# Will this change to a Trainium2 kernel pass its check?

The kernel runs 3 model parts in a row (bitnet, griffin, tinyllama) on the 8 cores of one Trainium2 chip. It is written with Tile and Bass and kept as a source tree under src/, which a build step joins into one file. The check builds it, runs it in the instruction-level simulator with the race detector on, and compares the outputs with a reference. The source before the change passes.

## The change

~~~diff
--- a/src/bitnet/loads.py
+++ b/src/bitnet/loads.py
@@ -10,9 +10,9 @@
         parts.append((m.cs[:, i, 0:2, :], f.ins[name][0:256, :].rearrange("(t p) e -> p t e", p=128)))
         parts.append((m.cs[0:64, i, 2, :], f.ins[name][256:320, :]))
     return [(m.cs, parts)]
-def own_columns(f, m):
-    x, sp = f.ins["bitnet_x"], f.nc.sync
-    pid, pair, half = f.ids.pid(sp), f.ids.pair(sp), f.ids.half(sp)
+def own_columns(f, m, engine):
+    x = f.ins["bitnet_x"]
+    pid, pair, half = f.ids.pid(engine), f.ids.pair(engine), f.ids.half(engine)
     own = x[:, bass.ds(pid * 256, 256)]
     parts = [(m.xo[:, 0:2, :], own[0:256, :].rearrange("(t p) c -> p t c", p=128)), (m.xo[0:64, 2, :], own[256:320, :])]
     cols = bass.ds(pair * 128 + 2048, 128)
--- a/src/common/vectors.py
+++ b/src/common/vectors.py
@@ -16,10 +16,10 @@
     COLS[_name] = len(ROWS)
     ROWS += [_name] * _count
 USED, FIRST = len(ROWS), 20
-def sources(f, name):
+def sources(f, name, engine):
     v = f.ins[name]
     if name == "bitnet_g_m":
-        pid, pair = f.ids.pid(f.nc.sync), f.ids.pair(f.nc.sync)
+        pid, pair = f.ids.pid(engine), f.ids.pair(engine)
         return [(0, 2, v[bass.ds(pid * 256, 256)].rearrange("(k p) -> k p", p=128)), (2, 1, v[bass.ds(pair * 128 + 2048, 128)].rearrange("(k p) -> k p", p=128))]
     if name == "griffin_taps":
         return [(0, 8, v[:, :].rearrange("j (k p) -> (j k) p", p=128))]
@@ -29,10 +29,10 @@
 def first_load(f):
     v = f.vectors
     return (v.first_rows, [(v.first_rows[:FIRST, :], f.ins["bitnet_g_a"][:].rearrange("(k p) -> k p", p=128))])
-def rest_loads(f, count):
+def rest_loads(f, count, engine):
     v, parts = f.vectors, []
     for name, first in COLS.items():
-        for at, n, src in sources(f, name):
+        for at, n, src in sources(f, name, engine):
             row = v.rows[first + at : first + at + n, :]
             parts.append((row.rearrange("p (a b) -> p a b", b=32) if src.shape[-1] == 32 else row, src))
     return [(v.rows, parts[i::count]) for i in range(count)]
--- a/src/schedule.py
+++ b/src/schedule.py
@@ -7,7 +7,7 @@
 from src.common import consts, tables, vectors, warm
 from src.common.exchange import Piece, Share, gather, row
 from src.common.frame import ORDERED
-from src.common.stream import HALF, THIN
+from src.common.stream import HALF, THIN, WIDE
 from src.griffin import branches, gates, prepare
 from src.griffin import down as griffin_down
 from src.griffin import gate_up as griffin_gate_up
@@ -48,16 +48,19 @@
     tiny_prepare.mask(f, e)
     lift.clear(f, m)
     down.clear_repeats(f, w)
-    f.ids.read(f.nc.gpsimd)
+    pool = f.nc.gpsimd
+    f.ids.read(pool)
+    small = vectors.rest_loads(f, 2, pool)
+    f.stream.load("vectors0", small[:1], engine=pool)
     f.ids.read(f.nc.vector)
     f.stream.load("bitnet_heads", bitnet_loads.heads(f, w))
     vectors.turn(f, True)
     lift.run(f, m, w)
+    f.stream.load("vectors1", bitnet_loads.own_columns(f, m, pool) + small[1:], engine=pool)
     f.stream.fine = True
     heads = [Piece(m.mixG0, m.mix0[:]), Piece(m.mixG1, m.mix1[:]), shared_head(m)]
     with gather(f, spreads=[m.mixG0, m.mixG1, m.mixG2, b.zG0, b.zG1, b.zG2, (b.stats, b.stats)], hops=4, spares=[m.spare[:]], local=[m.kvG]) as wire:
-        large, small = bitnet_loads.out_weights(f, w), bitnet_loads.own_columns(f, m) + vectors.rest_loads(f, 2)
-        attend.first(f, m, w, [small[0], large[0], *small[1:3], large[1], small[3]])
+        attend.first(f, m, w, bitnet_loads.out_weights(f, w))
         f.stream.load("bitnet_gate", hidden, share=HALF)
         f.stream.load("bitnet_lower", lower, share=THIN)
         spare = (f.consts.zero[:16, :8], m.spare)
@@ -96,7 +99,7 @@
         halves(wire, [g.xG1], [g.z1], "s0 h0 s1", rows[1])
         branches.run(f, g, gw)
         halves(wire, (g.uG0, g.uG1), (g.u0, g.u1), "s0 h0 s1 h1")
-    f.stream.load("keys_values", tiny_loads.keys_values(f, tw), engine=f.nc.gpsimd)
+    f.stream.load("keys_values", tiny_loads.keys_values(f, tw), engine=pool)
     warm.wait(f, "u", 2, bank=2)
 def shared_head(m):
     half = lambda x, r: x[..., TOKENS_HALF * (r % 2) : TOKENS_HALF * (r % 2 + 1)]
@@ -126,12 +129,13 @@
         griffin_mix_out.squares(f, g, 1)
         halves(wire, (g.zG0, g.zG1), (g.zz0, g.zz1), "s0 h0 s1 s2 h1", (g.statsz, g.row))
     keys, values = tiny_loads.past(f, e)
-    f.stream.load("caches", [keys] + tiny_loads.queries(f, tw) + [values], share=THIN)
+    f.stream.load("keys_queries", [keys] + tiny_loads.queries(f, tw), share=THIN)
     warm.wait(f, "z1", 2)
     back, rows = f.place("bitnet_back", hand_back.PLAN), hand_back.landing(f)
     own, last = f.place("griffin_back", griffin_back.PLAN), griffin_back.landing(f)
     with gather(f, spreads=[t.xG, (e.stats, e.stats)], shares=[g.sum1, g.sum0, b.sum2], home=[rows[:], last[128:, :]], hops=5) as wire:
         shares(wire, (b.sum2, down.sources(b, 2)))
+        f.stream.load("values", [values], engine=f.nc.gpsimd, share=4 * WIDE)
         griffin_gate_up.run(f, g, w)
         griffin_down.parts(f, g, w, 1)
         shares(wire, (g.sum1, griffin_down.sources(g, 1)))
~~~

## Review

The change moves the small loads of the first phase to the gpsimd queue, ahead of the gather, and splits the caches load. How does stream.load use engine, and which semaphores and waits does it set?

~~~text
$ cat -n src/common/stream.py | sed -n '1,80p'
1	from concourse import bass
2	from src.common.lines import Line, section
3	RING = 8
4	WIDE = 16384
5	HALF = 8192
6	THIN = 4096
7	def near_far(f, t, src, view, cols=slice(None), out=slice(None), engine=None):
8	    half, parts = src.shape[0] // 2, []
9	    for other in (False, True):
10	        rows = src[bass.ds(f.ids.die(engine or f.nc.sync, other) * half, half), cols]
11	        n = t.shape[1] // 2
12	        parts.append((t[:, n * other : n * (other + 1), out], view(rows)))
13	    return (t, parts)
14	class Stream:
15	    def __init__(self, f):
16	        self.f = f
17	        self.ring = [Line(f.tc, f"load{i}") for i in range(RING)]
18	        self.gate = Line(f.tc, "gate")
19	        self.soft = Line(f.tc, "soft")
20	        self.turn = 0
21	        self.fine = False
22	    def issue(self, s, loads, after=None, engine=None, share=WIDE):
23	        engine = engine or self.f.nc.sync
24	        if after and loads:
25	            engine.wait_ge(after[0].sem, after[1])
26	        for tensor, parts in loads:
27	            if engine is self.f.nc.gpsimd:
28	                line = self.soft
29	            else:
30	                line = self.ring[self.turn % RING]
31	                self.turn += 1
32	                if line.at:
33	                    engine.wait_ge(line.sem, line.at)
34	            for out, src in (piece for part in parts for piece in self.pieces(*part, share)):
35	                line.up(engine.dma_start(out=out, in_=src), 16)
36	            s.finish(line, line.at, tensor)
37	    def pieces(self, out, src, share):
38	        if not self.fine or len(out.shape) != 3 or out.shape[0] < 64:
39	            return [(out, src)]
40	        rows, row = out.shape[1], out.shape[0] // 16 * out.shape[2] * 2
41	        count = min(rows, max(1, round(rows * row / share)))
42	        cuts = max(1, row // share) if count == rows else 1
43	        spans, width = [slice(rows * k // count, rows * (k + 1) // count) for k in range(count)], out.shape[2] // cuts
44	        return [(out[:, span, width * c : width * (c + 1)], src[:, span, width * c : width * (c + 1)]) for span in spans for c in range(cuts)]
45	    def load(self, name, loads, engine=None, behind=(), share=WIDE):
46	        with section(self.f, name) as s:
47	            if behind:
48	                sp = self.f.nc.sync
49	                s.finish(self.gate, self.gate.up(sp.keepalive_nop([sp.lower_ap(t[:]) for t in behind])), *behind)
50	            self.issue(s, loads, engine=engine, share=share)
~~~

src/common/stream.py answers both questions. gpsimd loads all use the one line soft and skip the wait of lines 32 to 33, while the other loads rotate over 8 ring lines and wait before a line is reused in a section. Hazard so far: a soft count met by other increments. What do Line.up and section.finish do?

~~~text
$ cat -n src/common/lines.py | sed -n '1,80p'
1	from contextlib import contextmanager
2	class Line:
3	    def __init__(self, tc, name):
4	        self.sem, self.at = tc.alloc_semaphore(name), 0
5	    def up(self, inst, by=1):
6	        inst.then_inc(self.sem, by)
7	        self.at += by
8	        return self.at
9	class Section:
10	    def __init__(self):
11	        self.done = {}
12	    def finish(self, line, value, *tensors):
13	        self.done.setdefault((line.sem, value), []).extend(t[:] for t in tensors)
14	@contextmanager
15	def section(f, name):
16	    lines = f.engines + f.stream.ring + [f.stream.gate, f.stream.soft]
17	    for line in lines:
18	        line.at = 0
19	    s = Section()
20	    with f.tc.tile_critical(name=name, done=s.done):
21	        yield s
22	        for line in lines:
23	            if line.at:
24	                s.done.setdefault((line.sem, line.at), [])
~~~

Line.up adds to one semaphore and section restarts every Line at 0. The gpsimd loads share one semaphore. Which lines of src/ name gpsimd or the soft line?

~~~text
$ grep -rnE 'gpsimd|soft|pool' src
src/griffin/gates.py:31:    soft = g.soft[:].unsqueeze(2).broadcast_to([128, 2, 128])
src/griffin/gates.py:32:    n = f.dve.up(nc.vector.scalar_tensor_tensor(out=keep[:], in0=keep[:], scalar=1.0, in1=soft, op0=OP.add, op1=OP.mult))
src/griffin/gates.py:57:    s.finish(f.dve, at, u, m, keep, rest, gates, feeds, g.trail0, trail, side, g.soft)
src/griffin/plan.py:4:    "soft": ("fix", 5248, [128, 2], F32),
src/griffin/prepare.py:20:        at = f.dve.up(nc.vector.tensor_scalar(out=g.soft[:], in0=rate, scalar1=0.0, scalar2=None, op0=OP.max))
src/griffin/prepare.py:23:        at = f.dve.up(nc.vector.tensor_tensor(out=g.soft[:], in0=g.soft[:], in1=g.tmp[:], op=OP.add))
src/griffin/prepare.py:25:        f.dve.up(nc.vector.tensor_scalar(out=g.soft[:], in0=g.soft[:], scalar1=-4.0, scalar2=None, op0=OP.mult))
src/griffin/prepare.py:35:        s.finish(f.dve, f.dve.at, g.soft, g.half_r, g.half_i, g.bsum, g.tmp, f.vectors.cols)
src/schedule.py:51:    f.ids.read(f.nc.gpsimd)
src/schedule.py:99:    f.stream.load("keys_values", tiny_loads.keys_values(f, tw), engine=f.nc.gpsimd)
src/common/lines.py:16:    lines = f.engines + f.stream.ring + [f.stream.gate, f.stream.soft]
src/common/frame.py:11:        self.pe, self.act, self.dve, self.pool = (Line(tc, n) for n in ("pe", "act", "dve", "pool"))
src/common/frame.py:12:        self.engines = [self.pe, self.act, self.dve, self.pool]
src/common/stream.py:19:        self.soft = Line(f.tc, "soft")
src/common/stream.py:27:            if engine is self.f.nc.gpsimd:
src/common/stream.py:28:                line = self.soft
src/common/consts.py:20:        f.pool.up(nc.gpsimd.memset(c.ones[:], 1.0))
src/common/consts.py:21:        f.pool.up(nc.gpsimd.memset(c.causal[:], 0.0))
src/common/consts.py:22:        n = f.pool.up(nc.gpsimd.memset(c.ones32[:], 1.0))
src/common/consts.py:23:        nc.gpsimd.wait_ge(f.pool.sem, n)
src/common/consts.py:24:        f.pool.up(nc.gpsimd.affine_select(out=c.ident[:], in_=c.ones[:], pattern=[[-1, 128]], compare_op=OP.is_equal, fill=0.0, base=0, channel_multiplier=1))
src/common/consts.py:25:        f.pool.up(nc.gpsimd.affine_select(out=c.causal[:], in_=c.causal[:], pattern=[[-1, 128]], compare_op=OP.is_ge, fill=FAR, base=0, channel_multiplier=1))
src/common/consts.py:30:        s.finish(f.pool, f.pool.at, c.ident, c.ones, c.causal, c.ones32)
src/tinyllama/prepare.py:10:        n = f.pool.up(nc.gpsimd.memset(t.mask[:], 0.0))
src/tinyllama/prepare.py:13:            nc.gpsimd.wait_ge(f.pool.sem, n)
src/tinyllama/prepare.py:14:            n = f.pool.up(nc.gpsimd.affine_select(out=view, in_=view, pattern=[[-8, 24]], compare_op=OP.is_ge, fill=FAR, base=base, channel_multiplier=1))
src/tinyllama/prepare.py:15:            nc.gpsimd.wait_ge(f.pool.sem, n)
src/tinyllama/prepare.py:16:            n = f.pool.up(nc.gpsimd.affine_select(out=view, in_=view, pattern=[[8, 24]], compare_op=OP.is_ge, fill=FAR, base=7 - base, channel_multiplier=-1))
src/tinyllama/prepare.py:17:        s.finish(f.pool, n, t.mask)
src/tinyllama/loads.py:8:        parts += near_far(f, w.wkv, f.ins[name], chunks, out=slice(64 * i, 64 * i + 64), engine=f.nc.gpsimd)[1]
src/tinyllama/attend.py:4:from src.common.softmax import exps, peaks
src/tinyllama/attend.py:19:        soft = exps(f, s, groups, ready, t.peak, [t.p0, t.p1, *f.banks[4:8]])
src/tinyllama/attend.py:20:        turn(f, t, s, soft)
src/tinyllama/attend.py:35:def turn(f, t, s, soft):
src/tinyllama/attend.py:38:    for p, at, rows, softened in ((t.p0, 0, 128, soft[0]), (t.p1, 128, 64, soft[1])):
src/tinyllama/attend.py:39:        nc.tensor.wait_ge(f.act.sem, softened)
src/bitnet/down.py:13:        s.finish(f.pool, f.pool.up(f.nc.gpsimd.memset(w.wd2[:REPEATS], 0.0)), w.wd2)
src/bitnet/lift.py:34:        s.finish(f.pool, f.pool.at, m.cs, m.css, m.rs)
src/bitnet/lift.py:48:    nc.gpsimd.wait_ge(f.act.sem, f.act.at)
src/bitnet/lift.py:52:        f.pool.up(nc.gpsimd.tensor_scalar(out=m.css[:n, 0, t, :].rearrange("p (a e) -> p a e", a=2), in0=twice, scalar1=r, scalar2=None, op0=OP.mult))
(51 lines in all)
~~~

In the lines shown, only schedule.py passes gpsimd to stream.load. The change adds an engine argument to own_columns. Which tensors does own_columns write in src/bitnet/loads.py?

~~~text
$ cat -n src/bitnet/loads.py | sed -n '1,60p'
1	from concourse import bass
2	from src.bitnet.config import CHUNK_AT, REPEATS, REST_AT, SHARE, SHARED, TILES
3	from src.common.stream import near_far
4	def tokens(f, m):
5	    x = f.ins["bitnet_x"]
6	    return [(t, [(t[:n, :], x[t0 : t0 + n, :])]) for t, (t0, n) in zip((m.x0, m.x1, m.x2), TILES)]
7	def tables(f, m):
8	    parts = []
9	    for i, name in enumerate(("bitnet_cos", "bitnet_sin")):
10	        parts.append((m.cs[:, i, 0:2, :], f.ins[name][0:256, :].rearrange("(t p) e -> p t e", p=128)))
11	        parts.append((m.cs[0:64, i, 2, :], f.ins[name][256:320, :]))
12	    return [(m.cs, parts)]
13	def own_columns(f, m):
14	    x, sp = f.ins["bitnet_x"], f.nc.sync
15	    pid, pair, half = f.ids.pid(sp), f.ids.pair(sp), f.ids.half(sp)
16	    own = x[:, bass.ds(pid * 256, 256)]
17	    parts = [(m.xo[:, 0:2, :], own[0:256, :].rearrange("(t p) c -> p t c", p=128)), (m.xo[0:64, 2, :], own[256:320, :])]
18	    cols = bass.ds(pair * 128 + 2048, 128)
19	    both = [(m.xs[:, 0, :], x[bass.ds(half * 160, 128), cols]), (m.xs[0:32, 1, :], x[bass.ds(half * 160 + 128, 32), cols])]
20	    return [(m.xo, parts), (m.xs, both)]
21	def heads(f, w):
22	    die, core = f.ids.die(f.nc.sync), f.ids.pid(f.nc.sync) % 4
23	    unit = die * 5 + core + core // 3
24	    k, v, q = (f.ins[n] for n in ("bitnet_w_k", "bitnet_w_v", "bitnet_w_q"))
25	    chunks, loads = lambda rows: rows.rearrange("(k p) c -> p k c", p=128), []
26	    for i, t in enumerate((w.wkv0, w.wkv1)):
27	        rows = slice(1280 * i, 1280 * (i + 1))
28	        loads.append((t, [(t[:, :, 128 * j : 128 * (j + 1)], chunks(x[rows, bass.ds(unit // 2 * 128, 128)])) for j, x in enumerate((k, v))]))
29	    for i, t in enumerate((w.wq0, w.wq1)):
30	        loads.append((t, [(t[:], chunks(q[1280 * i : 1280 * (i + 1), bass.ds(unit * 256, 256)]))]))
31	    return loads + [(w.wqs, [(w.wqs[:], chunks(q[:, bass.ds(die * 1280 + core // 2 * 128 + 256 * SHARED, 128)]))])]
32	def out_weights(f, w):
33	    src, loads = f.ins["bitnet_w_o"], []
34	    pid, pair = f.ids.pid(f.nc.sync), f.ids.pair(f.nc.sync)
35	    for s, t in enumerate((w.wo0, w.wo1)):
36	        view = lambda rows, s=s: rows.rearrange("(u s p) c -> s p u c", s=2, p=128)[s]
37	        loads.append((t, [part for cols, out in ((bass.ds(pid * 256, 256), slice(0, 256)), (bass.ds(pair * 128 + 2048, 128), slice(256, 384)))
38	                          for part in near_far(f, t, src, view, cols, out)[1]]))
39	    return loads
40	def gate_weights(f, w):
41	    loads, gate, up = [], f.ins["bitnet_w_gate"], f.ins["bitnet_w_up"]
42	    for j, (a, b) in enumerate(((w.wg0, w.wu0), (w.wg1, w.wu1), (w.wg2, w.wu2))):
43	        rows = slice(0, 2048) if j < 2 else slice(2048, 2560)
44	        view = (lambda r: r.rearrange("(r j p) c -> j p r c", j=2, p=128)[j]) if j < 2 else (lambda r: r.rearrange("(r p) c -> p r c", p=128))
45	        part = lambda t, src, cols, out: near_far(f, t, src[rows, :], view, cols, out)[1]
46	        loads += [(a, part(a, gate, slice(None), slice(0, SHARE)) + part(a, up, slice(REST_AT, None), slice(SHARE, None))), (b, part(b, up, slice(0, REST_AT), slice(None)))]
47	    return loads
48	def down_weights(f, w):
49	    src, loads = f.ins["bitnet_w_down"], []
50	    for j, t in enumerate((w.wd0, w.wd1, w.wd2, w.wd3)):
51	        skip = REPEATS if j == 2 else 0
52	        rows = slice(CHUNK_AT[j] + skip, CHUNK_AT[j] + 128) if j < 3 else slice(REST_AT, SHARE)
53	        out = t[skip : skip + rows.stop - rows.start, :]
54	        loads.append((t, [tuple(x.rearrange("p (a c) -> p a c", c=512) for x in (out, src[rows, :]))]))
55	    return loads
~~~

vectors0 and vectors1 are both on soft and write parts of rows, and counts restart per section. Is there a documentation page on critical sections, their done semaphores and gpsimd DMA?

~~~text
$ grep -rnE 'done=|[Ss]oftware DGE|swdge|SWDGE|DMA ring|descriptor ring|tile_critical' docs
(library or docs, not printed)
~~~

docs/trainium-docs/engines/05-dma-engines.md, line 152, states that with two DMAs in flight on one semaphore a wait for the count of the first can pass before its data has fully landed; lines 169 to 180 state that Pool keeps its own count for the semaphores of software DMAs. Which lines of the page on Tile speak of done and of critical sections?

~~~text
$ grep -rnE 'done=|Critical sections|`done`|critical section|SWDGE|software.DGE|collective\(' docs/trainium-docs/programming-models/02-tile.md
(library or docs, not printed)
~~~

Only software DMAs change soft here according to stream.py lines 27 to 35. The Tile page treats critical sections, counts from entry and sharing of a semaphore from line 116 on. What does it say of two sections in flight on one semaphore?

~~~text
$ cat -n docs/trainium-docs/programming-models/02-tile.md | sed -n '134,186p'
(library or docs, not printed)
~~~

Tile page line 157: an increment of a listed semaphore is held back until the section before has made its full count (line 174 excepts increments from other cores), so the DMAs of vectors1 are kept behind those of vectors0. Inside vectors1 the tiles xo, xs and rows get three different soft values with all DMAs in flight. Which lines read xo, xs and rows?

~~~text
$ grep -rnE 'm\.xo|m\.xs|v\.rows|turn_own|\.runs|"values"' src
src/schedule.py:71:        lift.turn_own(f, m)
src/common/vectors.py:36:            row = v.rows[first + at : first + at + n, :]
src/common/vectors.py:38:    return [(v.rows, parts[i::count]) for i in range(count)]
src/common/vectors.py:41:    rows, cols, n = (v.first_rows, v.first_cols, FIRST) if first else (v.rows, v.cols, USED)
src/tinyllama/loads.py:4:    return [(x, [(x[:], f.ins[f"tinyllama_{n}_past"][:, 0].rearrange("b (p j) e -> p b (j e)", j=5))]) for n, x in (("k", t.k), ("v", t.runs))]
src/tinyllama/attend.py:23:        n = f.dve.up(f.nc.vector.tensor_copy(out=t.v[:, j], in_=t.runs[:, :, 64 * j : 64 * (j + 1)]))
src/tinyllama/attend.py:24:    s.finish(f.dve, n, t.v, t.runs)
src/bitnet/lift.py:64:def turn_own(f, m):
src/bitnet/lift.py:67:    with section(f, "bitnet_turn_own") as s:
src/bitnet/lift.py:70:                nc.tensor.transpose(view[:, 320 * j + t0 : 320 * j + t0 + n], m.xo[:n, t, 128 * j : 128 * (j + 1)], f.consts.ident[:n, :n])
src/bitnet/lift.py:72:            inst = nc.tensor.transpose(view[:, 640 + 128 * t : 640 + 128 * t + n], m.xs[:n, t, :], f.consts.ident[:n, :n])
src/bitnet/lift.py:75:        s.finish(f.pe, f.pe.at, m.xo, m.xs, f.consts.ident)
src/bitnet/loads.py:17:    parts = [(m.xo[:, 0:2, :], own[0:256, :].rearrange("(t p) c -> p t c", p=128)), (m.xo[0:64, 2, :], own[256:320, :])]
src/bitnet/loads.py:19:    both = [(m.xs[:, 0, :], x[bass.ds(half * 160, 128), cols]), (m.xs[0:32, 1, :], x[bass.ds(half * 160 + 128, 32), cols])]
src/bitnet/loads.py:20:    return [(m.xo, parts), (m.xs, both)]
~~~

Do the readers of xo and xs in src/bitnet/lift.py wait for an intermediate value of soft, or does anything make them wait for the total of vectors1?

~~~text
$ cat -n src/bitnet/lift.py | sed -n '28,105p'
28	                freed.append(f.dve.up(inst))
29	        project_kv(f, m, w, freed)
30	        scale_tables(f, m)
31	        s.finish(f.pe, f.pe.at, *x, c.ident, w.wkv0, w.wkv1, f.banks[3], f.banks[6], m.hT)
32	        s.finish(f.act, f.act.at, m.junk, m.ss, m.rs, c.eps, *x)
33	        s.finish(f.dve, f.dve.at, m.hT, f.vectors.first_cols, *f.banks[:3])
34	        s.finish(f.pool, f.pool.at, m.cs, m.css, m.rs)
35	def clear(f, m):
36	    with section(f, "bitnet_clear") as s:
37	        s.finish(f.dve, f.dve.up(f.nc.vector.memset(m.ss[:], 1.0)), m.ss)
38	        s.finish(f.dve, f.dve.up(f.nc.vector.memset(tokens(m.kv)[64:, 2, :], 0.0)), m.kv)
39	def squares(f, m, x):
40	    nc = f.nc
41	    for t, (_, n) in enumerate(TILES):
42	        if t:
43	            nc.scalar.wait_ge(f.act.sem, f.act.at)
44	        f.act.up(nc.scalar.activation(out=m.junk[:n, :], in_=x[t][:n, :], func=ACT.Square, accum_out=m.ss[:n, t : t + 1]))
45	    inverse_root(f, m.rs[:], m.ss[:], WIDTH)
46	def scale_tables(f, m):
47	    nc = f.nc
48	    nc.gpsimd.wait_ge(f.act.sem, f.act.at)
49	    for t, (_, n) in enumerate(TILES):
50	        r = m.rs[:n, t : t + 1]
51	        twice = m.cs[:n, 0, t, :].unsqueeze(1).broadcast_to([n, 2, 64])
52	        f.pool.up(nc.gpsimd.tensor_scalar(out=m.css[:n, 0, t, :].rearrange("p (a e) -> p a e", a=2), in0=twice, scalar1=r, scalar2=None, op0=OP.mult))
53	        f.pool.up(nc.gpsimd.tensor_scalar(out=m.css[:n, 1, t, 64:], in0=m.cs[:n, 1, t, :], scalar1=r, scalar2=None, op0=OP.mult))
54	        f.pool.up(nc.gpsimd.tensor_scalar(out=m.css[:n, 1, t, :64], in0=m.cs[:n, 1, t, :], scalar1=r, scalar2=-1.0, op0=OP.mult, op1=OP.mult))
55	def project_kv(f, m, w, freed):
56	    nc = f.nc
57	    for j in (0, 1):
58	        for k in range(20):
59	            if j == 0 and k in (0, 8, 16):
60	                nc.tensor.wait_ge(f.dve.sem, freed[6 + k // 8])
61	            t = (w.wkv0, w.wkv1)[k // 10]
62	            inst = nc.tensor.matmul(f.banks[3 + 3 * j][:, :320], lhsT=t[:, k % 10, 128 * j : 128 * (j + 1)], rhs=m.hT[:, k, :], start=k == 0, stop=k == 19)
63	        f.pe.up(inst)
64	def turn_own(f, m):
65	    nc = f.nc
66	    view = narrow(f.banks[5], 800)
67	    with section(f, "bitnet_turn_own") as s:
68	        for j in (0, 1):
69	            for t, (t0, n) in enumerate(TILES):
70	                nc.tensor.transpose(view[:, 320 * j + t0 : 320 * j + t0 + n], m.xo[:n, t, 128 * j : 128 * (j + 1)], f.consts.ident[:n, :n])
71	        for t, n in ((0, 128), (1, 32)):
72	            inst = nc.tensor.transpose(view[:, 640 + 128 * t : 640 + 128 * t + n], m.xs[:n, t, :], f.consts.ident[:n, :n])
73	        nc.scalar.wait_ge(f.pe.sem, f.pe.up(inst))
74	        f.act.up(nc.scalar.copy(out=m.xT[:], in_=view))
75	        s.finish(f.pe, f.pe.at, m.xo, m.xs, f.consts.ident)
76	        s.finish(f.act, f.act.at, m.xT, f.banks[5])
~~~

lift.py lines 68 to 75: the PE transposes read xo and then xs with no wait for rows in the body. The docs grep gave line 152 of the engine page: such an intermediate wait can pass before the first DMA has fully landed. What do the simulator sources say of a race on a semaphore?

~~~text
$ grep -rnE '[Ss]emaphore race|semaphore_race|SemaphoreRace|racy wait|race_detect|RaceDetect' lib/concourse
(library or docs, not printed)
~~~

race_detector.pyi line 42 lists a SemaphoreRace, but its rule was not printed. Line 152 of docs/trainium-docs/engines/05-dma-engines.md was cut off in the grep. What does it say in full on two DMAs in flight on one semaphore, and is there an exception for one queue?

~~~text
$ cat -n docs/trainium-docs/engines/05-dma-engines.md | sed -n '145,156p'
(library or docs, not printed)
~~~

Line 152 makes no exception for one queue. The rule of SemaphoreRace was not read. Does the check stop on a soft wait that different DMAs of vectors1 can meet?

## Verdict

1. The change sends rest_loads, own_columns and the values load through gpsimd. stream.py lines 27 to 28 put these on the one semaphore soft.
2. Before, each entry of the list of loads took the next ring line, and lines 30 to 33 waited before a line was reused, so a tensor's value was met by its own DMAs.
3. Now vectors1 issues xo (2 DMAs), xs (2 DMAs) and every second part of rest_loads for rows without a wait between them. Line 36 lists xo at 32, xs at 64 and rows at a higher value of soft.
4. lift.turn_own (lift.py lines 68 to 72) reads xo, then xs, on PE with no wait of its own. Tile adds soft >= entry + 32 for xo. The increments of xs and rows can meet that while xo is in flight; the engine page, line 152, makes no exception for one queue. This weighs most and fires: semaphore race.
5. vectors0 against vectors1: Tile holds back this core's increments of soft in vectors1 until vectors0 has made its full count (Tile page line 157), and vectors0 has one tensor. Closed.
6. Soft takes the DMAs of gpsimd loads alone, per stream.py lines 27 to 35. Closed.

Forecast: semaphore race.

## The check

~~~text
tile_stack_bitnet_griffin_tinyllama.py: 45 modules, 1935 lines
E   concourse.bass_interp.WorkerRaceCondition: Worker process crashed during simulation: 1 (exit code 1), 2 (exit code 1), 3 (exit code 1), 4 (exit code 1), 5 (exit code 1), 7 (exit code 1), 8 (exit code 1)
E   Worker 1 raised bass_rust.SemaphoreRace: PE (I-3976) waits for semaphore $114 soft >= 144, which can be met by Pool (I-600) (incremented it to 128), Pool (I-601) (incremented it to 144) and also by Pool (I-609) (incremented it to 272), Pool (I-610) (incremented it to 288): on hardware the wait may pass after either.
E   (The other workers' errors are in this exception's `raised`, and on stderr.)
1 failed
~~~

## Finding the cause

The check confirms the semaphore race on soft: PE waits for at least 144 with increments to 272 and 288 also in reach. Do the other crashed workers name the same wait, or does check.log show a second kind of failure?

~~~text
$ grep -rnE 'Race|waits for semaphore|[Dd]eadlock|[Uu]ninit|[Ww]arn' check.log
29:bass_rust.SemaphoreRace: PE (I-3976) waits for semaphore $114 soft >= 144, which can be met by Pool (I-600) (incremented it to 128), Pool (I-601) (incremented it to 144) and also by Pool (I-609) (incremented it to 272), Pool (I-610) (incremented it to 288): on hardware the wait may pass after either.
43:bass_rust.SemaphoreRace: PE (I-3976) waits for semaphore $114 soft >= 144, which can be met by Pool (I-600) (incremented it to 128), Pool (I-601) (incremented it to 144) and also by Pool (I-609) (incremented it to 272), Pool (I-610) (incremented it to 288): on hardware the wait may pass after either.
57:bass_rust.SemaphoreRace: PE (I-3976) waits for semaphore $114 soft >= 144, which can be met by Pool (I-600) (incremented it to 128), Pool (I-601) (incremented it to 144) and also by Pool (I-609) (incremented it to 272), Pool (I-610) (incremented it to 288): on hardware the wait may pass after either.
71:bass_rust.SemaphoreRace: PE (I-3976) waits for semaphore $114 soft >= 144, which can be met by Pool (I-600) (incremented it to 128), Pool (I-601) (incremented it to 144) and also by Pool (I-609) (incremented it to 272), Pool (I-610) (incremented it to 288): on hardware the wait may pass after either.
85:bass_rust.SemaphoreRace: PE (I-3976) waits for semaphore $114 soft >= 144, which can be met by Pool (I-600) (incremented it to 128), Pool (I-601) (incremented it to 144) and also by Pool (I-609) (incremented it to 272), Pool (I-610) (incremented it to 288): on hardware the wait may pass after either.
99:bass_rust.SemaphoreRace: PE (I-3976) waits for semaphore $114 soft >= 144, which can be met by Pool (I-600) (incremented it to 128), Pool (I-601) (incremented it to 144) and also by Pool (I-609) (incremented it to 272), Pool (I-610) (incremented it to 288): on hardware the wait may pass after either.
113:bass_rust.SemaphoreRace: PE (I-3976) waits for semaphore $114 soft >= 144, which can be met by Pool (I-600) (incremented it to 128), Pool (I-601) (incremented it to 144) and also by Pool (I-609) (incremented it to 272), Pool (I-610) (incremented it to 288): on hardware the wait may pass after either.
127:E   concourse.bass_interp.WorkerRaceCondition: Worker process crashed during simulation: 1 (exit code 1), 2 (exit code 1), 3 (exit code 1), 4 (exit code 1), 5 (exit code 1), 7 (exit code 1), 8 (exit code 1)
128:E   Worker 1 raised bass_rust.SemaphoreRace: PE (I-3976) waits for semaphore $114 soft >= 144, which can be met by Pool (I-600) (incremented it to 128), Pool (I-601) (incremented it to 144) and also by Pool (I-609) (incremented it to 272), Pool (I-610) (incremented it to 288): on hardware the wait may pass after ei
~~~

A cure would list the soft tensors at the total of their load. Which callers of issue and load exist in src/, so that a changed listing on gpsimd reaches no other load?

~~~text
$ grep -rnE 'stream\.(issue|load)\(|self\.issue\(' src
src/schedule.py:42:    f.stream.load("bitnet_tokens", bitnet_loads.tokens(f, m), engine=f.nc.scalar)
src/schedule.py:43:    f.stream.load("bitnet_first", [vectors.first_load(f)])
src/schedule.py:46:    f.stream.load("bitnet_tables", bitnet_loads.tables(f, m), engine=f.nc.scalar)
src/schedule.py:54:    f.stream.load("vectors0", small[:1], engine=pool)
src/schedule.py:56:    f.stream.load("bitnet_heads", bitnet_loads.heads(f, w))
src/schedule.py:59:    f.stream.load("vectors1", bitnet_loads.own_columns(f, m, pool) + small[1:], engine=pool)
src/schedule.py:64:        f.stream.load("bitnet_gate", hidden, share=HALF)
src/schedule.py:65:        f.stream.load("bitnet_lower", lower, share=THIN)
src/schedule.py:83:    f.stream.load("behind_z", griffin_loads.branches(f, gw) + griffin_hidden[:2], behind=b.zG2[:1])
src/schedule.py:91:        f.stream.load("griffin_weights", late, behind=[b.sum1], share=THIN)
src/schedule.py:102:    f.stream.load("keys_values", tiny_loads.keys_values(f, tw), engine=pool)
src/schedule.py:120:        f.stream.load("griffin_down", griffin_loads.down(f, w), share=THIN)
src/schedule.py:132:    f.stream.load("keys_queries", [keys] + tiny_loads.queries(f, tw), share=THIN)
src/schedule.py:138:        f.stream.load("values", [values], engine=f.nc.gpsimd, share=4 * WIDE)
src/schedule.py:159:    f.stream.load("behind_x3", tiny_loads.out(f, w), behind=t.xG)
src/common/stream.py:50:            self.issue(s, loads, engine=engine, share=share)
src/bitnet/attend.py:83:        f.stream.issue(s, rides, share=HALF)
~~~

All seven traces in check.log name the same PE wait on soft, and no second kind of failure is printed. The gpsimd loads are vectors0, vectors1, keys_values and values, and vectors1 alone lists several tensors. Does the kernel pass when soft tensors are listed at the total of their load?

PE (I-3976) waits for soft >= 144, which Pool DMAs I-609 (to 272) and I-610 (to 288) can also meet. vectors0 carries 7 parcels, half of the 14 parts that rest_loads builds, and ends at 7 x 16 = 112. vectors1 then issues two DMAs for xo (128, 144), two for xs (176) and 7 for rows (176 + 112 = 288) with no wait between them. src/common/stream.py line 36 lists xo at 32 from the section's entry, so the transposes of lift.turn_own wait for 112 + 32 = 144 while the later DMAs are still in flight. The change set this off by moving own_columns and the second list of rest_loads to one gpsimd load; on sync each had a ring line of its own.

~~~diff
--- a/src/common/stream.py
+++ b/src/common/stream.py
@@ -33,7 +33,10 @@
                     engine.wait_ge(line.sem, line.at)
             for out, src in (piece for part in parts for piece in self.pieces(*part, share)):
                 line.up(engine.dma_start(out=out, in_=src), 16)
-            s.finish(line, line.at, tensor)
+            if line is not self.soft:
+                s.finish(line, line.at, tensor)
+        if engine is self.f.nc.gpsimd:
+            s.finish(self.soft, self.soft.at, *[tensor for tensor, _ in loads])
     def pieces(self, out, src, share):
         if not self.fine or len(out.shape) != 3 or out.shape[0] < 64:
             return [(out, src)]
~~~

xo, xs and rows of vectors1 are listed at its total, so PE waits for 288 on soft, which needs every DMA of that section. The semaphore race should go, and the kernel likely passes; the values load inside the gather is the remaining doubt.

~~~text
tile_stack_bitnet_griffin_tinyllama.py: 45 modules, 1938 lines
Relative error of output 0 in the simulator: 6.164e-03
Relative error of output 1 in the simulator: 7.808e-03
Relative error of output 2 in the simulator: 7.855e-03
1 passed
~~~

## Why

In src/schedule.py, the load vectors1 put its DMAs for xo, xs and rows on the semaphore soft with no wait between them, and src/common/stream.py listed xo at the count before the later increments. With vectors0 ending at 112, the PE wait for xo stood at soft >= 144. The changed kernel stopped with SemaphoreRace, which named Pool increments to 128 and 144, and also to 272 and 288, as able to meet that wait. With the patch, which lists every tensor of a gpsimd load at the load's last soft value and leaves the moved loads in place, the check passed.

In these runs, a tile listed at a soft value inside its load failed when later DMAs of that load raised soft without a wait, while tiles listed at their load's last soft value held.

Read before the verdict: src/common/stream.py:1-80, src/common/lines.py:1-80, src/bitnet/loads.py:1-60, docs/trainium-docs/programming-models/02-tile.md:134-186, src/bitnet/lift.py:28-105, docs/trainium-docs/engines/05-dma-engines.md:145-156.
